# Will this change to a Trainium2 kernel pass its check?

The kernel runs 3 model parts in a row (w2v, aftf, olmo1) on the 8 cores of one Trainium2 chip. It is written with Tile and Bass and kept as a source tree under src/, which a build step joins into one file. The check builds it, runs it in the instruction-level simulator with the race detector on, and compares the outputs with a reference. The source before the change passes.

## The change

~~~diff
--- a/src/schedule.py
+++ b/src/schedule.py
@@ -35,35 +35,37 @@
         w2v_enter.rows_first(K)
         gather(K, "h0_1", "h0_s")
         both = attend.Attend(K, (w2v.A, w2v.B))
-        attend.steps(K, both, 12, qkv.Rest(K, load.project(K) + load.kept(K) + load.after(K) + load.up(K)), head=lambda s: w2v_enter.tiles(K, s))
+        rest = qkv.Rest(K, load.project(K) + load.kept(K) + load.after(K) + load.up(K))
+        attend.steps(K, both, 12, rest, head=lambda s: w2v_enter.tiles(K, s))
         scatter(K, "mixA_d", "mixA_s")
-        attend.steps(K, both, 5, kept=attend.FLIPS)
+        attend.steps(K, both, 5, rest, kept=attend.FLIPS)
         project.matmuls(K, A, aftf_load.rows(K) + olmo1_load.gate_up(K, "up00"))
         project.statistics(K, A)
         project.norm(K, A)
         project.columns(K, A)
         gather(K, "hA_d", "hA_s")
         project.bias(K, A)
-        attend.steps(K, both, 9)
-        scatter(K, "mixB_d", "mixB_s")
+        attend.steps(K, both, 7)
         tables.load(K, ACTF.Gelu_apprx_tanh)
         mlp.run(K, A, range(4), loads=load.down(K) + olmo1_load.vectors(K) + aftf_load.positions(K) + olmo1_load.gate_up(K, "up01"))
         mlp.run(K, A, downs=range(4))
         scatter(K, "pA_d0", "pA_s0")
         mlp.run(K, A, downs=range(4, 8))
         pA = scatter(K, "pA_d1", "pA_s1", later=True)
-        project.matmuls(K, B)
-        project.statistics(K, B)
+        attend.steps(K, both, 4)
         aftf_load.columns(K)
         pA()
+        scatter(K, "mixB_d", "mixB_s")
     with exchange.round_of(K, 5, "x1_d", "hB_d", "mix2_d", "h2_d0", "h2_d1"):
         finish.run(K, A, ("stg2", 0), aftf_load.early(K) + aftf_load.after(K))
         enter.run(K, a["yA"])
         project.columns(K, aftf_groups.ENTER)
         x1 = gather(K, "x1_d", "x1_s", later=True)
+        project.matmuls(K, B)
+        near.weigh(K)
+        project.statistics(K, B)
         project.norm(K, B)
         project.columns(K, B)
-        near.weigh(K)
         near.flip(K)
         olmo1_load.cast(K)
         x1()
--- a/src/w2v/attend.py
+++ b/src/w2v/attend.py
@@ -12,7 +12,7 @@
         yield q - g.spans[b][0], q // 256, q % 256 // 32, (stop - q) // 32
         q = stop
 FLIPS = (4, 6)
-BREAK = 2
+BREAK = 4
 class Attend:
     def __init__(self, K, groups):
         self.K, self.s, self.i = K, None, 0
--- a/src/w2v/enter.py
+++ b/src/w2v/enter.py
@@ -42,10 +42,13 @@
         s.last(s.pe, a["rows0"], a["rows1"], a["ones"], a["ident"], a["xe1"], a["h0_0"], a["wk1"], a["xt0"], a["xt1"], a.pair[2])
         s.last(s.pool, st, a["power"])
         s.free(normal[-1], a["xt0"], a["xt1"], a["xt2"], a["xt3"])
+        s.free(sums, a["sq"], a["xt3"], a["xt4"])
+        for mark in done[0]:
+            s.free(mark, a["h0_0"], a.pair[0])
         for e in (s.act, s.dve):
-            s.last(e, a["h0_0"], a["vec0"], st, a.pair[0], a.pair[3])
+            s.last(e, a["vec0"], st, a.pair[3])
         s.last(s.dve, a["vec1"])
-        s.last(s.act, a["sq"], a["xt3"], a["xt4"], a.pair[2])
+        s.last(s.act, a.pair[2])
 def tiles(K, s):
     nc, a, st = K.nc, K.A, K.A["st1"]
     third = norms.rstd(s, nc, st[:, 4:5, :], EPS, a["power"][:, 0:1], norms.moments(s, nc, st[:, 4, :], D))
--- a/src/w2v/plan.py
+++ b/src/w2v/plan.py
@@ -52,7 +52,7 @@
     "bd1": (68 * KB, (96, 1024), BF16, 0, 13),
     "st1": (62 * KB + 512, (128, 6, 16), F32, 0, 1),
     "stg1": (197 * KB + 768, (128, 2, 16), F32, 4, 13),
-    "att1": (63 * KB, (128, 22, 4), F32, 2, 6),
+    "att1": (63 * KB, (128, 24, 4), F32, 2, 6),
     "zg": (64 * KB, (96, 1024), BF16, 4, 7),
 }
 
--- a/src/w2v/qkv.py
+++ b/src/w2v/qkv.py
@@ -38,9 +38,9 @@
 def parity(cols, odd):
     return cols.rearrange("p (i two) -> p i two", two=2)[:, :, odd]
 class Rest:
-    CHUNKS = {2: (1, 1), 3: (1, 1), 4: (1, 1), 5: (2, 1), 6: (1, 1), 7: (1, 0), 8: (1, 1), 9: (1, 1), 10: (1, 0), 11: (1, 0)}
+    CHUNKS = {2: (1, 1), 3: (1, 1), 4: (1, 1), 5: (2, 1), 6: (1, 1), 7: (1, 0), 12: (3, 0), 13: (0, 1), 14: (0, 1), 15: (0, 1)}
     WARM = {0: 3, 1: 3, 2: 1}
-    NEEDS = (5, 10, 11)
+    NEEDS = (5, 11, 12)
     def __init__(self, K, loads):
         self.K, self.h0, self.h1, self.marks, self.loads = K, K.A["h0_0"], K.A["h0_1"], [], loads
         self.free = {5: [], 7: []}
@@ -52,14 +52,10 @@
         n = self.CHUNKS.get(i, (0, 0))[place]
         for _ in range(n):
             next(self.pieces)
-        if n:
-            s.last(s.pe, self.h0, self.h1, *(K.A[f"w{n}1"] for n in "qkv"))
-            for e in (s.act, s.dve):
-                s.last(e, K.A.pair[2], K.A.pair[3])
         if place and i in self.WARM:
             warm.matmuls(K, K.A.bank(5), self.WARM[i])
             s.last(s.pe, K.A["ident"], K.A.pair[2])
-    def project(self, bank, cols, w, tokens, by, last=True):
+    def project(self, bank, cols, w, tokens, by, block=1):
         ps = self.K.A.bank(bank)[:, cols]
         self.s.pe.wait(*self.free[bank])
         for k in range(8):
@@ -67,8 +63,10 @@
             if k < 7 and k % by == by - 1:
                 yield
         self.full = self.s.pe.tick(step)
+        self.s.last(self.s.pe, self.K.A[w], self.K.A[f"h0_{block}"])
     def ready(self, bank, mark):
         self.free[bank] = [mark]
+        self.s.last(mark[0], self.K.A.pair[bank // 2])
         self.marks.append(mark)
     def all(self):
         K, h0, h1 = self.K, self.h0, self.h1
@@ -98,7 +96,7 @@
         s.last(s.act, vT)
         self.ready(7, valued(K, s, s.act, 5, 5, ps, s.pe.tick(step)))
         yield
-        yield from self.project(7, slice(0, 320), "wq1", lambda k: parity(h0[:, k, :], 0), 3)
+        yield from self.project(7, slice(0, 320), "wq1", lambda k: parity(h0[:, k, :], 0), 3, block=0)
         self.ready(7, queries(K, self.s, "B", 0, 320, seven[:, 0:320], self.full))
         yield
         yield from self.project(7, slice(0, 192), "wq1", lambda k: self.some(k, 0), 8)
~~~

## Review

The diff moves the chunks of Rest and replaces its per-step last marks with marks inside project and ready. This read of src/w2v/qkv.py, from the hunk around class Rest, asks what each piece of the generator reads and writes, and what NEEDS and CHUNKS decide.

~~~text
$ cat -n src/w2v/qkv.py | sed -n '1,80p'
1	from src.common import warm
2	from src.common.types import ACTF, ALU
3	from src.w2v.config import BLOCK
4	from src.w2v.load import BK, BQ
5	def features(K, ps, w, cols):
6	    for k in range(8):
7	        step = K.nc.tensor.matmul(ps, lhsT=K.A[w][:, k, :], rhs=cols(k), start=k == 0, stop=k == 7)
8	    return step
9	def values(K, ps, cols):
10	    for k in range(8):
11	        step = K.nc.tensor.matmul(ps, lhsT=cols(k), rhs=K.A["wv1"][:, k, :], start=k == 0, stop=k == 7)
12	    return step
13	def zeros(K):
14	    for e in range(2):
15	        K.nc.gpsimd.memset(K.A[f"kT{e}"][64 - 64 * e : 128 - 64 * e, :], 0.0)
16	def keys(K, s, clock, c, n, ps, full):
17	    nc = K.nc
18	    clock.wait(full)
19	    for e in range(2):
20	        kT, rows = K.A[f"kT{e}"], slice(64 * e, 64 * e + 64)
21	        out, bias = kT[rows, c : c + n], K.A["vec0"][rows, BK : BK + 1]
22	        if clock is s.act:
23	            step = nc.scalar.activation(out=out, in_=ps[rows, :], func=ACTF.Identity, bias=bias)
24	        else:
25	            step = nc.vector.tensor_scalar(out=out, in0=ps[rows, :], scalar1=bias, scalar2=None, op0=ALU.add)
26	        s.last(clock, kT, K.A["vec0"])
27	    return clock.tick(step)
28	def queries(K, s, g, c, n, ps, full):
29	    q, b = K.A["q" + g], K.A["vec0"][:, BQ : BQ + 1]
30	    s.dve.wait(full)
31	    s.last(s.dve, q, K.A["vec0"])
32	    return s.dve.tick(K.nc.vector.tensor_scalar(out=q[:, c : c + n], in0=ps, scalar1=b, scalar2=0.125, op0=ALU.add, op1=ALU.mult))
33	def valued(K, s, clock, t, n, ps, full):
34	    clock.wait(full)
35	    s.last(clock, K.A["v"])
36	    copy = K.nc.scalar.copy if clock is s.act else K.nc.vector.tensor_copy
37	    return clock.tick(copy(K.A["v"][:, t : t + n, :], ps.rearrange("p (t f) -> p t f", f=128)))
38	def parity(cols, odd):
39	    return cols.rearrange("p (i two) -> p i two", two=2)[:, :, odd]
40	class Rest:
41	    CHUNKS = {2: (1, 1), 3: (1, 1), 4: (1, 1), 5: (2, 1), 6: (1, 1), 7: (1, 0), 8: (1, 1), 9: (1, 1), 10: (1, 0), 11: (1, 0)}
42	    WARM = {0: 3, 1: 3, 2: 1}
43	    NEEDS = (5, 10, 11)
44	    def __init__(self, K, loads):
45	        self.K, self.h0, self.h1, self.marks, self.loads = K, K.A["h0_0"], K.A["h0_1"], [], loads
46	        self.free = {5: [], 7: []}
47	        self.pieces = self.all()
48	    def go(self, s, i, place):
49	        K, self.s = self.K, s
50	        if not place and i in self.NEEDS:
51	            s.pe.wait(*self.marks)
52	        n = self.CHUNKS.get(i, (0, 0))[place]
53	        for _ in range(n):
54	            next(self.pieces)
55	        if n:
56	            s.last(s.pe, self.h0, self.h1, *(K.A[f"w{n}1"] for n in "qkv"))
57	            for e in (s.act, s.dve):
58	                s.last(e, K.A.pair[2], K.A.pair[3])
59	        if place and i in self.WARM:
60	            warm.matmuls(K, K.A.bank(5), self.WARM[i])
61	            s.last(s.pe, K.A["ident"], K.A.pair[2])
62	    def project(self, bank, cols, w, tokens, by, last=True):
63	        ps = self.K.A.bank(bank)[:, cols]
64	        self.s.pe.wait(*self.free[bank])
65	        for k in range(8):
66	            step = self.K.nc.tensor.matmul(ps, lhsT=self.K.A[w][:, k, :], rhs=tokens(k), start=k == 0, stop=k == 7)
67	            if k < 7 and k % by == by - 1:
68	                yield
69	        self.full = self.s.pe.tick(step)
70	    def ready(self, bank, mark):
71	        self.free[bank] = [mark]
72	        self.marks.append(mark)
73	    def all(self):
74	        K, h0, h1 = self.K, self.h0, self.h1
75	        first, rest = (lambda k: h1[:, :, 80 * k : 80 * k + 64]), (lambda k: h1[:, :, 80 * k + 64 : 80 * k + 80])
76	        five, seven = K.A.bank(5), K.A.bank(7)
77	        yield from self.project(7, slice(0, 512), "wk1", first, 2)
78	        K.stream.put(K, self.s, self.loads, self.full)
79	        self.ready(7, keys(K, self.s, self.s.act, BLOCK, 512, seven, self.full))
80	        yield
~~~

Lines 77 to 80 show the first projection, wk1 into bank 7, drawn in several pieces, with a load put after it; NEEDS at line 51 waits on the whole list of marks. The generator continues past line 80. This read asks which piece falls to each next call, so that the new CHUNKS can be counted out.

~~~text
$ cat -n src/w2v/qkv.py | sed -n '80,135p'
80	        yield
81	        yield from self.project(5, slice(0, 128), "wk1", rest, 8)
82	        yield
83	        yield from self.project(5, slice(128, 320), "wq1", lambda k: self.some(k, 1), 8)
84	        keys(K, self.s, self.s.dve, BLOCK + 512, 128, five[:, 0:128], self.full)
85	        self.ready(5, queries(K, self.s, "A", 320, 192, five[:, 128:320], self.full))
86	        yield
87	        yield from self.project(7, slice(0, 512), "wv1", first, 2)
88	        self.transposed(7, seven, 0, 512)
89	        yield
90	        yield from self.project(5, slice(0, 128), "wv1", rest, 8)
91	        self.transposed(5, five[:, 0:128], 512, 128)
92	        yield
93	        s, vT, ps = self.s, K.A["vT"], K.A.half(7)[:, 0:640]
94	        s.pe.wait(*self.free[5], *self.free[7])
95	        for t in range(5):
96	            step = K.nc.tensor.transpose(ps[:, 128 * t : 128 * t + 128], vT[:, 128 * t : 128 * t + 128], K.A["ident"][:, :])
97	        s.last(s.pe, vT, K.A["ident"])
98	        s.last(s.act, vT)
99	        self.ready(7, valued(K, s, s.act, 5, 5, ps, s.pe.tick(step)))
100	        yield
101	        yield from self.project(7, slice(0, 320), "wq1", lambda k: parity(h0[:, k, :], 0), 3)
102	        self.ready(7, queries(K, self.s, "B", 0, 320, seven[:, 0:320], self.full))
103	        yield
104	        yield from self.project(7, slice(0, 192), "wq1", lambda k: self.some(k, 0), 8)
105	        yield
106	        yield from self.project(7, slice(192, 320), "wq1", lambda k: h1[:, 6:8, 80 * k : 80 * k + 64], 8)
107	        yield
108	        yield from self.project(7, slice(320, 448), "wq1", rest, 8)
109	        self.ready(7, queries(K, self.s, "B", 320, 448, seven[:, 0:448], self.full))
110	        yield
111	    def some(self, k, odd):
112	        return self.h1[:, 0:6, 80 * k : 80 * k + 64].rearrange("p r (i two) -> p r i two", two=2)[:, :, :, odd]
113	    def transposed(self, bank, ps, c, n):
114	        self.s.act.wait(self.full)
115	        self.ready(bank, self.s.act.tick(self.K.nc.scalar.copy(self.K.A["vT"][:, c : c + n], ps)))
~~~

Lines 77 to 110 give eighteen pieces: 1-4 keys, 5-6 keys and queries A, 7-12 values, 13-15 queries B 0:320, 16-18 queries B 320:768. With the new CHUNKS, piece 15 falls in step 12 place 0 and piece 18 in step 15 place 1, after the last NEEDS. This read of src/w2v/attend.py asks when a step reads qB and what wait stands before it.

~~~text
$ cat -n src/w2v/attend.py | sed -n '1,80p'
1	from src.common.section import section
2	from src.common.types import ACTF, ALU, AX
3	from src.w2v.config import BLOCK
4	from src.w2v.load import BV
5	def units(g, b):
6	    q0, n = g.spans[b]
7	    return [(g, b, e, q0 + 128 * i, 128 * i) for i in range(n // 128) for e in range(2)] + [(g, b, None, q0 + n - 64, n - 64)]
8	def pieces(g, b):
9	    q, end = g.spans[b][0], sum(g.spans[b])
10	    while q < end:
11	        stop = min(end, (q // 256 + 1) * 256)
12	        yield q - g.spans[b][0], q // 256, q % 256 // 32, (stop - q) // 32
13	        q = stop
14	FLIPS = (4, 6)
15	BREAK = 2
16	class Attend:
17	    def __init__(self, K, groups):
18	        self.K, self.s, self.i = K, None, 0
19	        first, second = ([u for b in range(2) for u in units(g, b)] for g in groups)
20	        self.todo = first + [None] * BREAK + second
21	        self.exps, self.scaled, self.flipped, self.copied, self.mixed = [], [], [], [], []
22	    def into(self, s):
23	        self.s = s
24	    def ends(self, i):
25	        if not 0 <= i < len(self.todo) or not self.todo[i]:
26	            return False
27	        after = self.todo[i + 1] if i + 1 < len(self.todo) else None
28	        return not after or after[:2] != self.todo[i][:2]
29	    def at(self, i):
30	        return self.todo[i] if 0 <= i < len(self.todo) else None
31	    def step(self, rest=None):
32	        K, s, i, n = self.K, self.s, self.i, len(self.todo)
33	        if self.at(i - 4):
34	            self.copied.append(copy(K, s, self.todo[i - 4], i - 4, *self.flipped[i - 4]))
35	        elif 0 <= i - 4 < n:
36	            self.copied.append(self.copied[-1])
37	        if rest:
38	            rest.go(s, i, 0)
39	        if self.at(i):
40	            self.exps.append(weigh(K, s, self.todo[i], i, self.exps[-2:-1], [m for m, _ in self.flipped[i - 4 : i - 3]]))
41	        elif i < n:
42	            self.exps.append(self.exps[-1])
43	        if rest:
44	            rest.go(s, i, 1)
45	        if self.at(i - 3):
46	            self.flipped.append(flip(K, s, i - 3, FLIPS[(i - 3) % 2], self.scaled[i - 3], self.copied[-2:-1]))
47	        elif 0 <= i - 3 < n:
48	            self.flipped.append((self.flipped[-1][0], FLIPS[(i - 3) % 2]))
49	        if self.at(i - 1):
50	            self.scaled.append(scale(K, s, i - 1, self.exps[i - 1]))
51	        elif 0 <= i - 1 < n:
52	            self.scaled.append(self.scaled[-1])
53	        if self.ends(i - 4):
54	            self.mixed.append(mix(K, s, *self.todo[i - 4][:2], self.copied[-2:], self.mixed[-1:]))
55	        self.i += 1
56	def weigh(K, s, unit, i, pair_free, p_free):
57	    nc, a = K.nc, K.A
58	    g, b, e, q0, _ = unit
59	    q, pair, p, att = a["q" + g.name], a.pair[i % 2], a[f"p{i % 4}"], a["att1"]
60	    st = att[:, i, :]
61	    s.pe.wait(*pair_free)
62	    for half in range(2):
63	        c = BLOCK * b + 320 * half
64	        for e1 in (0, 1) if e is None else (e,):
65	            rows, kT = slice(64 * e1, 64 * e1 + 64), a[f"kT{e1}"]
66	            out, cols = (pair[rows, half, 0:320], slice(q0, q0 + 64)) if e is None else (pair[:, half, 0:320], slice(q0, q0 + 128))
67	            step = nc.tensor.matmul(out, lhsT=q[:, cols], rhs=kT[:, c : c + 320], start=True, stop=True)
68	    s.dve.wait(s.pe.tick(step))
69	    top = s.dve.tick(nc.vector.tensor_reduce(out=st[:, 0:1], in_=pair[:, :, 0:320], axis=AX.XY, op=ALU.max, negate=True))
70	    s.act.wait(top, *p_free)
71	    out = p[:, :].rearrange("p (h c) -> p h c", h=2)
72	    s.last(s.pe, q, a["kT0"], a["kT1"])
73	    s.last(s.act, pair, att, p)
74	    return s.act.tick(nc.scalar.activation(out=out, in_=pair[:, :, 0:320], func=ACTF.Exp, bias=st[:, 0:1], scale=1.0, accum_out=st[:, 1:2]))
75	def scale(K, s, i, ready):
76	    nc, p, att = K.nc, K.A[f"p{i % 4}"], K.A["att1"]
77	    st = att[:, i, :]
78	    s.dve.wait(ready)
79	    s.dve.wait(s.dve.tick(nc.vector.reciprocal(st[:, 2:3], st[:, 1:2])))
80	    s.last(s.dve, p, att)
~~~

Lines 37 to 40 run rest.go before weigh, and weigh waits only on exps two steps back before reading q at line 67. If B starts at step 12, its queries are written there with no visible PE wait. Other open hazards: pair banks at new steps, h0_0 and wq1 release, mixB order. This read asks how steps opens sections and uses kept.

~~~text
$ cat -n src/w2v/attend.py | sed -n '80,150p'
80	    s.last(s.dve, p, att)
81	    return s.dve.tick(nc.vector.tensor_scalar(out=p[:, :], in0=p[:, :], scalar1=st[:, 2:3], scalar2=None, op0=ALU.mult))
82	def flip(K, s, i, bank, ready, bank_free):
83	    nc, p, ps = K.nc, K.A[f"p{i % 4}"], K.A.half(bank)
84	    s.pe.wait(ready, *bank_free)
85	    for r in range(5):
86	        step = nc.tensor.transpose(ps[:, 128 * r : 128 * r + 128], p[:, 128 * r : 128 * r + 128], K.A["ident"][:, :])
87	    s.last(s.pe, p, K.A["ident"], K.A.pair[bank // 2])
88	    return s.pe.tick(step), bank
89	def copy(K, s, unit, i, ready, bank):
90	    nc, a = K.nc, K.A
91	    _, b, e, _, c = unit
92	    cols = a.half(bank)[:, 0:640].rearrange("p (r t) -> p r t", r=5)
93	    clock, put = (s.dve, nc.vector.tensor_copy) if i % 4 == 3 else (s.act, nc.scalar.copy)
94	    clock.wait(ready)
95	    for e1 in (0, 1) if e is None else (e,):
96	        pT, n = a[f"pT{2 * b + e1}"], 64 if e is None else 128
97	        step = put(pT[:, :, c : c + n], cols[:, :, 64 * e1 : 64 * e1 + 64] if e is None else cols)
98	        s.last(clock, pT, a.pair[bank // 2])
99	    return clock.tick(step)
100	def mix(K, s, g, b, ready, bank_free):
101	    nc, a, n = K.nc, K.A, g.spans[b][1]
102	    out, mixed = a.bank(5)[:, 0:n], a[f"mix{g.name}_s"]
103	    s.pe.wait(*ready, *bank_free)
104	    for r in range(5):
105	        for e in range(2):
106	            rows, pT = slice(64 * e, 64 * e + 64), a[f"pT{2 * b + e}"]
107	            step = nc.tensor.matmul(out[rows, :], lhsT=a["v"][:, 5 * b + r, rows], rhs=pT[:, r, 0:n], start=r == 0, stop=r == 4)
108	            s.last(s.pe, pT, a["v"])
109	    s.dve.wait(s.pe.tick(step))
110	    for c, h, s0, ns in pieces(g, b):
111	        dst, src = mixed[:, s0 : s0 + ns, 32 * h : 32 * h + 32], out[:, c : c + 32 * ns].rearrange("p (s i) -> p s i", i=32)
112	        step = nc.vector.tensor_scalar(out=dst, in0=src, scalar1=a["vec1"][:, BV : BV + 1], scalar2=None, op0=ALU.add)
113	    s.last(s.dve, mixed, a["vec1"], a.pair[2])
114	    return s.dve.tick(step)
115	def steps(K, attend, n, rest=None, kept=FLIPS[:1], head=None):
116	    with section(K, f"attend{attend.i}") as s:
117	        if head:
118	            head(s)
119	        attend.into(s)
120	        for _ in range(n):
121	            attend.step(rest)
122	    assert len(attend.copied) == len(attend.flipped) or attend.flipped[-1][1] in kept, "the transposes of a paused unit would be lost"
~~~

The step code calls s.last, wait and tick through a section object; section is imported at line 1 of src/w2v/attend.py. This grep asks where section and its clocks are defined and whether wait is a true semaphore wait.

~~~text
$ grep -rnE 'def |class |wait_ge|then_inc|sem' src/common/section.py
3:def whole(t):
5:class Clock:
6:    def __init__(self, section, engine, sem):
7:        self.section, self.engine, self.sem, self.n, self.seen = section, engine, sem, 0, {}
8:    def tick(self, step):
9:        step.then_inc(self.sem, 1)
12:    def wait(self, *marks):
16:                self.engine.wait_ge(clock.sem, n)
17:class Section:
18:    def __init__(self, nc, sems, done):
21:        self.clocks = [Clock(self, getattr(nc, e), sem) for e, sem in zip(ENGINES, sems)]
23:    def free(self, mark, *tensors):
24:        self.done.setdefault((mark[0].sem, mark[1]), []).extend(map(whole, tensors))
25:    def last(self, clock, *tensors):
28:    def close(self):
33:                self.done.setdefault((c.sem, c.n), [])
35:def section(K, name):
38:        s = Section(K.nc, K.sems, done)
~~~

Line 116 of src/w2v/attend.py shows that each steps call opens its own section, so the 12-step section ends before step 12. The grep puts the real wait_ge at line 16 of src/common/section.py. This read asks what wait does with marks from a closed section, and what orders instructions inside one section.

~~~text
$ cat -n src/common/section.py | sed -n '1,60p'
1	from contextlib import contextmanager
2	ENGINES = ("tensor", "scalar", "vector", "gpsimd")
3	def whole(t):
4	    return t[tuple(slice(None) for _ in t.shape)]
5	class Clock:
6	    def __init__(self, section, engine, sem):
7	        self.section, self.engine, self.sem, self.n, self.seen = section, engine, sem, 0, {}
8	    def tick(self, step):
9	        step.then_inc(self.sem, 1)
10	        self.n += 1
11	        return self, self.n
12	    def wait(self, *marks):
13	        for clock, n in marks:
14	            if clock.section is self.section and self.seen.get(clock, 0) < n:
15	                self.seen[clock] = n
16	                self.engine.wait_ge(clock.sem, n)
17	class Section:
18	    def __init__(self, nc, sems, done):
19	        self.done, self.at_end, self.loads = done, {}, {}
20	        self.sp = Clock(self, nc.sync, None)
21	        self.clocks = [Clock(self, getattr(nc, e), sem) for e, sem in zip(ENGINES, sems)]
22	        self.pe, self.act, self.dve, self.pool = self.clocks
23	    def free(self, mark, *tensors):
24	        self.done.setdefault((mark[0].sem, mark[1]), []).extend(map(whole, tensors))
25	    def last(self, clock, *tensors):
26	        for t in tensors:
27	            self.at_end[clock, t.name] = t
28	    def close(self):
29	        for (clock, _), t in self.at_end.items():
30	            self.free((clock, clock.n), t)
31	        for c in self.clocks:
32	            if c.n:
33	                self.done.setdefault((c.sem, c.n), [])
34	@contextmanager
35	def section(K, name):
36	    done = {}
37	    with K.nc.named_scope(name), K.tc.tile_critical(name=name, done=done):
38	        s = Section(K.nc, K.sems, done)
39	        yield s
40	        s.close()
~~~

Lines 14 to 16 show that wait skips marks of a closed section, and lines 23 to 33 file tensors in done under a semaphore and a count, through free and at close; inside one section these lines show no automatic ordering. So at step 12 the NEEDS wait covers nothing. This grep asks what docs say of tile_critical ordering, the race detector and unwritten reads, since that decides the result name.

~~~text
$ grep -rnE 'tile_critical|[Rr]ace detect|race_detect|uninitiali[sz]ed|unwritten' docs
(library or docs, not printed)
~~~

Line 118 of docs/trainium-docs/programming-models/02-tile.md says that Tile puts no waits of its own between the instructions of a critical section's body. So qB at step 12 depends on explicit waits. From the plan.py hunk, this read of src/w2v/plan.py asks where qB, wq1, h0_0, h0_1 and att1 lie, who shares their bytes, and until which round.

~~~text
$ cat -n src/w2v/plan.py | sed -n '1,75p'
1	from src.common.types import BF16, F32
2	KB = 1024
3	PLAN = {
4	    **{f"xt{t}": ((46 + 2 * t) * KB, (128, 1024), BF16, 0, 0) for t in range(5)},
5	    "xe1": (56 * KB, (80, 1024), BF16, 0, 0),
6	    "sq": (33 * KB, (128, 4, 1024), BF16, 0, 0),
7	    "h0_s": (58 * KB, (128, 8, 80), BF16, 0, 1),
8	    "h0_0": (0, (128, 8, 640), BF16, 0, 2),
9	    "h0_1": (10 * KB, (128, 8, 640), BF16, 0, 2),
10	    "wq1": (121 * KB, (128, 8, 128), BF16, 0, 2),
11	    "wk1": (123 * KB, (128, 8, 128), BF16, 0, 2),
12	    "wv1": (125 * KB, (128, 8, 128), BF16, 0, 2),
13	    "vT": (190 * KB, (128, 640), BF16, 1, 2),
14	    "qA": (135 * KB, (128, 512), BF16, 0, 6),
15	    "qB": (136 * KB, (128, 768), BF16, 0, 6),
16	    "kT0": (137 * KB + 512, (128, 1280), BF16, 0, 5),
17	    "kT1": (159 * KB, (128, 1280), BF16, 0, 5),
18	    "v": (140 * KB, (128, 10, 128), BF16, 0, 6),
19	    "p0": (142 * KB + 512, (128, 640), BF16, 2, 6),
20	    "p1": (142 * KB + 1792, (128, 640), BF16, 2, 6),
21	    "p2": (142 * KB + 3072, (128, 640), BF16, 2, 6),
22	    "p3": (142 * KB + 4352, (128, 640), BF16, 2, 6),
23	    **{f"pT{i}": ((181 * KB, 147 * KB + 512)[i // 2] + 4480 * (i % 2), (128, 5, 448), BF16, 2, 6) for i in range(4)},
24	    "wo1": (70 * KB, (128, 8, 1024), BF16, 0, 7),
25	    "wup1": (86 * KB, (128, 8, 512), BF16, 0, 9),
26	    "wdn1": (94 * KB, (128, 4, 1024), BF16, 0, 11),
27	    "xA": (102 * KB, (64, 1024), F32, 0, 8),
28	    "xB": (106 * KB, (96, 1024), F32, 0, 13),
29	    "xAb": (110 * KB, (64, 1024), BF16, 0, 5),
30	    "xBb": (112 * KB, (96, 1024), BF16, 0, 7),
31	    "mixA_s": (114 * KB, (128, 8, 64), BF16, 2, 4),
32	    "mixA_d": (115 * KB, (128, 8, 64), BF16, 0, 4),
33	    "mixB_s": (116 * KB, (128, 8, 96), BF16, 3, 7),
34	    "mixB_d": (117 * KB + 512, (128, 8, 96), BF16, 0, 7),
35	    "hA_s": (121 * KB, (128, 8, 64), BF16, 4, 6),
36	    "hB_s": (122 * KB, (128, 8, 96), BF16, 7, 9),
37	    "hA_d": (127 * KB, (128, 8, 512), BF16, 0, 6),
38	    "hB_d": (143 * KB, (128, 8, 768), BF16, 7, 9),
39	    "hidA": (159 * KB, (128, 4, 512), BF16, 6, 6),
40	    "hidB": (159 * KB, (128, 4, 768), BF16, 9, 11),
41	    **{f"pA_s{h}": (165 * KB + 4096 * h, (128, 8, 256), BF16, 6, 8) for h in range(2)},
42	    **{f"pA_d{h}": (173 * KB + 4096 * h, (128, 8, 256), BF16, 0, 8) for h in range(2)},
43	    **{f"pB_s{h}": (181 * KB + 6144 * h, (128, 8, 384), BF16, 11, 13) for h in range(2)},
44	    **{f"pB_d{h}": (143 * KB + 6144 * h, (128, 8, 384), BF16, 11, 13) for h in range(2)},
45	    "yA": (193 * KB, (64, 1024), BF16, 8, 10),
46	    "yB": (195 * KB, (96, 1024), BF16, 13, 14),
47	    "rows0": (22 * KB, (1, 2304), BF16, 0, 0),
48	    "rows1": (27 * KB, (1, 2688), BF16, 0, 1),
49	    "vec0": (198 * KB + 576, (128, 18), F32, 0, 2),
50	    "vec1": (197 * KB, (128, 40), F32, 0, 13),
51	    "bo1": (66 * KB, (1, 1024), BF16, 0, 7),
52	    "bd1": (68 * KB, (96, 1024), BF16, 0, 13),
53	    "st1": (62 * KB + 512, (128, 6, 16), F32, 0, 1),
54	    "stg1": (197 * KB + 768, (128, 2, 16), F32, 4, 13),
55	    "att1": (63 * KB, (128, 22, 4), F32, 2, 6),
56	    "zg": (64 * KB, (96, 1024), BF16, 4, 7),
57	}
~~~

Lines 15 and 10 place qB at 136 KB from phase 0 and wq1 at 121 KB to phase 2, where hA_s follows in phase 4; line 55 places att1 at 63 KB with 22 slots of 16 bytes, which the diff makes 24, still below 64 KB. No other entry here lies on qB's bytes. This grep asks how lib reports a read of SBUF before its write against a race.

~~~text
$ grep -rnE '[Uu]ninit|[Uu]nwritten|never written|RaceCondition|DataRace|RaceError|class .*Race|def .*race' lib/concourse
(library or docs, not printed)
~~~

The grep pointed to lib/concourse/race_detector.pyi line 41 for race exceptions, without showing when they are raised against an unwritten read. From that file this grep asks whether detection happens while instructions run and which exception belongs to unordered SBUF accesses, or reads of bytes that nothing wrote.

~~~text
$ grep -rnE 'reads? .*(before|never|nothing|not).*(writ|initial)|race detector.*(first|before|after|order|raises|stops|runs)|NaN.*(fill|memory|start)|(uninit|garbage|poison)' docs
(library or docs, not printed)
~~~

Those doc lines did not show whether unwritten SBUF or the race is reported first for unordered SBUF accesses. The earlier lib grep pointed to lib/concourse/race_detector.pyi lines 41 to 54. This read asks at which moment the detector examines an access and how it treats a read ahead of its write.

~~~text
$ cat -n lib/concourse/race_detector.pyi | sed -n '1,80p'
(library or docs, not printed)
~~~

The stub lines did not show when an access is examined or how an early read is treated; they import memory_access_tracker and bass_interp_rust. This grep asks whether the interpreter stubs show a check on reads of uninitialised or stale bytes, since the step 12 read of qB could be reported as that instead of as a race.

~~~text
$ grep -rnE 'uninit|not been written|never been written|stale|check_nan|require_finite|fill_nan|poison|race_detect[a-z_]*( *=|:)' lib/concourse/bass_interp_rust.pyi
(library or docs, not printed)
~~~

The stub grep showed a check on uninitialized reads, on by default, and, at line 1012 of lib/concourse/bass_interp_rust.pyi, a test of whether an allocation's memory begins as poison; it did not show whether the check covers SBUF or precedes the race report. Step 12 reads qB without a wait on its writer. The question for the run is which report comes first.

## Verdict

1. BREAK 4 moves group B's first unit from step 10 to step 12, if group A has eight units as att1's 22 slots suggest (spans were not read). Lines 77-110 of qkv.py give 18 pieces; both CHUNKS tables ask for 18.
2. Before, piece 15 (line 102, DVE writes qB 0:320) ran at step 9, and NEEDS 10 made PE wait on its mark before weigh.
3. Now pieces 13, 14 and 15 run inside go(12, 0), after the NEEDS 12 wait. That wait sees only marks of the closed 12-step section, which section.py line 14 skips.
4. attend.py line 40 then runs weigh(12): line 61 waits on exps of step 10, also an old section's mark, and line 67 reads qB on PE. Tile puts no waits of its own between the instructions of one section's body. DVE must first wait for PE's tick (qkv.py line 30), so PE likely reads qB first, still unwritten; plan.py line 15 shows qB alone on its bytes in that table.
5. Piece 18 at step 15 precedes block 1 at step 17. att1 closes: 63 KB plus 24 times 16 bytes stays below 64 KB.
6. Open, unread: h0_0 and wq1 release, enter.py marks, project.matmuls and near.weigh order, mixB queue order.
7. The step 12 read weighs most: a bad read, with a data race report as the alternative.

Forecast: bad read.

## The check

~~~text
tile_stack_w2v_aftf_olmo1.py: 39 modules, 1448 lines
E   concourse.bass_interp.WorkerFailure: Worker process crashed during simulation: 1 (exit code 1), 2 (exit code 1), 3 (exit code 1), 4 (exit code 1), 5 (exit code 1), 6 (exit code 1), 7 (exit code 1), 8 (exit code 1)
E   Worker 1 raised RuntimeError: Attempt to read data for sbuf tensor timed_kernel/qB_114 (id: 27) accessed memory that's uninitialized [len(self.mem_ids) = 154]
E   caused by RuntimeError: in instruction I-950: OpDebugInfo(OpDebugInfoData { op_name: None, tensorizer_id: None, filename: Some("tile_stack_w2v_aftf_olmo1.py"), lineno: Some(925), bass_funcname: Some("w2v_attend__weigh"), kernel_name: Some("test_tile_stack_w2v_aftf_olmo1:timed_kernel/attend12"), 
E   (The other workers' errors are in this exception's `raised`, and on stderr.)
1 failed
~~~

## Finding the cause

The run names qB uninitialized at weigh in attend12, as the unordered step 12 read would give. From that message this read of the changed src/w2v/qkv.py asks where the NEEDS wait now stands against the pieces.

~~~text
$ cat -n src/w2v/qkv.py | sed -n '40,72p'
40	class Rest:
41	    CHUNKS = {2: (1, 1), 3: (1, 1), 4: (1, 1), 5: (2, 1), 6: (1, 1), 7: (1, 0), 12: (3, 0), 13: (0, 1), 14: (0, 1), 15: (0, 1)}
42	    WARM = {0: 3, 1: 3, 2: 1}
43	    NEEDS = (5, 11, 12)
44	    def __init__(self, K, loads):
45	        self.K, self.h0, self.h1, self.marks, self.loads = K, K.A["h0_0"], K.A["h0_1"], [], loads
46	        self.free = {5: [], 7: []}
47	        self.pieces = self.all()
48	    def go(self, s, i, place):
49	        K, self.s = self.K, s
50	        if not place and i in self.NEEDS:
51	            s.pe.wait(*self.marks)
52	        n = self.CHUNKS.get(i, (0, 0))[place]
53	        for _ in range(n):
54	            next(self.pieces)
55	        if place and i in self.WARM:
56	            warm.matmuls(K, K.A.bank(5), self.WARM[i])
57	            s.last(s.pe, K.A["ident"], K.A.pair[2])
58	    def project(self, bank, cols, w, tokens, by, block=1):
59	        ps = self.K.A.bank(bank)[:, cols]
60	        self.s.pe.wait(*self.free[bank])
61	        for k in range(8):
62	            step = self.K.nc.tensor.matmul(ps, lhsT=self.K.A[w][:, k, :], rhs=tokens(k), start=k == 0, stop=k == 7)
63	            if k < 7 and k % by == by - 1:
64	                yield
65	        self.full = self.s.pe.tick(step)
66	        self.s.last(self.s.pe, self.K.A[w], self.K.A[f"h0_{block}"])
67	    def ready(self, bank, mark):
68	        self.free[bank] = [mark]
69	        self.s.last(mark[0], self.K.A.pair[bank // 2])
70	        self.marks.append(mark)
71	    def all(self):
72	        K, h0, h1 = self.K, self.h0, self.h1
~~~

Lines 50 to 54 show that the NEEDS wait stands before the pieces, so at step 12 it misses the mark that piece 15 appends. The question for this run is whether the check passes when PE waits after the pieces of place 0.

Worker 1 names tensor qB, read uninitialized in weigh inside attend12, on source that now runs pieces 13, 14 and 15 in step 12 place 0. Rest.go waits first, at lines 50-51 of src/w2v/qkv.py, and draws the pieces at lines 53-54. The mark of the DVE write of qB 0:320 (piece 15) is appended after that wait, and the earlier marks belong to the closed section, which Clock.wait skips. weigh then waits on an exps mark of the earlier section, also skipped, so PE reads qB at line 67 of src/w2v/attend.py while DVE has not yet written it. The new CHUNKS and NEEDS entries for step 12 set it off: in the source before the change piece 15 ran at step 9 and NEEDS 10 waited one step later.

~~~diff
--- a/src/w2v/qkv.py
+++ b/src/w2v/qkv.py
@@ -47,11 +47,11 @@
         self.pieces = self.all()
     def go(self, s, i, place):
         K, self.s = self.K, s
-        if not place and i in self.NEEDS:
-            s.pe.wait(*self.marks)
         n = self.CHUNKS.get(i, (0, 0))[place]
         for _ in range(n):
             next(self.pieces)
+        if not place and i in self.NEEDS:
+            s.pe.wait(*self.marks)
         if place and i in self.WARM:
             warm.matmuls(K, K.A.bank(5), self.WARM[i])
             s.last(s.pe, K.A["ident"], K.A.pair[2])
~~~

The uninitialized read of qB should go, since PE waits for the DVE mark of piece 15 before weigh at step 12; steps 5 and 11 keep their marks. The check likely passes; the release of h0_0 and wq1 and the moved mixB calls were not read and remain the risk.

~~~text
tile_stack_w2v_aftf_olmo1.py: 39 modules, 1448 lines
E   concourse.bass_interp.WorkerFailure: Worker process crashed during simulation: 1 (exit code 1), 2 (exit code 1), 3 (exit code 1), 4 (exit code 1), 5 (exit code 1), 6 (exit code 1), 7 (exit code 1)
E   Worker 1 raised RuntimeError: Attempt to read data for sbuf tensor timed_kernel/xBb_132 (id: 45) accessed memory that's potentially conflicting with
E     - timed_kernel/xC_181 (debug: Some(OpDebugInfo(OpDebugInfoData { op_name: None, tensorizer_id: None, filename: Some("tile_stack_w2v_aftf_olmo1.py"), lineno: Some(415), bass_funcname: Some("common_arena__Arena.__init__"), kernel_name: Some("test_tile_stack_w2v_aftf_olmo1:timed_kernel"), 
E    [len(self.mem_ids) = 154]
E   caused by RuntimeError: in instruction I-1699: OpDebugInfo(OpDebugInfoData { op_name: None, tensorizer_id: None, filename: Some("tile_stack_w2v_aftf_olmo1.py"), lineno: Some(595), bass_funcname: Some("common_project__statistics"), kernel_name: Some("test_tile_stack_w2v_aftf_olmo1:timed_kernel/stats_xB"), 
E   (The other workers' errors are in this exception's `raised`, and on stderr.)
1 failed
~~~

The run no longer names qB; statistics of B now reads xBb after xC took its bytes. From src/w2v/plan.py line 30, xBb at 112 KB ends in phase 7. This grep asks where xC lies and from which phase, and who writes xC.

~~~text
$ grep -rnE '\bxC\b|"xC|xBb|x\{|\bxb\b' src
src/common/project.py:21:    x, xb, sc = a[p.x], a[p.xb], a[p.scratch][0:T, p.row, :]
src/common/project.py:25:            s.dve.wait(s.dve.tick(nc.vector.tensor_tensor(out=x[:, cols], in0=xb[:, cols], in1=ps[0:T, :], op=ALU.add)))
src/common/project.py:29:        s.last(s.dve, x, xb)
src/aftf/groups.py:4:PROJECT = SimpleNamespace(T=MINE, mix="mix2_d", w="wo2", bias_row=None, halves=(0, 2), xb="xC", x="xC", z="zg2", scratch="stg2", row=1, eps=EPS, after="bd2")
src/aftf/groups.py:8:        wdn="wdn2", ps=f"p2_{h}_s", pd=f"p2_{h}_d", x="xC", y="y2",
src/aftf/plan.py:22:    "xC": (110 * KB, (64, 1024), F32, 8, 15),
src/aftf/enter.py:12:        s.pool.tick(nc.gpsimd.tensor_tensor(out=a["xC"][:, :], in0=x[:, :], in1=a["bo2"][:, :], op=ALU.add))
src/aftf/enter.py:14:        s.last(s.pool, x, a["xC"], a["bo2"], a["power"])
src/w2v/groups.py:7:        T=g.mine, mix=f"mix{n}_d", w="wo1", bias_row="bo1", halves=((0, 2), (6, 7))["AB".index(n)], xb=f"x{n}b", x="x" + n, z="zg", h=f"h{n}_s", scratch="stg1", row="AB".index(n), vec="vec1", gain=GM, bias=BM, eps=EPS,
src/w2v/plan.py:30:    "xBb": (112 * KB, (96, 1024), BF16, 0, 7),
src/w2v/attend.py:102:    out, mixed = a.bank(5)[:, 0:n], a[f"mix{g.name}_s"]
src/w2v/load.py:27:        t = K.A[f"x{g.name}b"]
~~~

The message names Arena.__init__ for xC and statistics for the reader. This grep asks which lines of src/common/project.py touch tiles by name, since those in matmuls and statistics are accesses that moved with the two calls for B.

~~~text
$ grep -rnE . src/common/project.py
1:from src.common import norms
2:from src.common.section import section
3:from src.common.types import ACTF, ALU
4:def matmuls(K, p, loads=()):
5:    nc, a, T = K.nc, K.A, p.T
6:    mix, w = a[p.mix], a[p.w]
7:    with section(K, "project_" + p.x) as s:
8:        for half, bank in enumerate(p.halves):
9:            ps, cols = a.bank(bank)[0:T, :], slice(512 * half, 512 * half + 512)
10:            if p.bias_row:
11:                nc.tensor.matmul(ps, lhsT=a["ones"][0:1, 0:T], rhs=a[p.bias_row][0:1, cols], start=True, stop=False)
12:                s.last(s.pe, a["ones"], a[p.bias_row])
13:            for r in range(8):
14:                mm = nc.tensor.matmul(ps, lhsT=mix[:, r, :], rhs=w[:, r, cols], start=r == 0 and not p.bias_row, stop=r == 7)
15:                if half == r == 0:
16:                    K.stream.put(K, s, loads, s.pe.tick(mm))
17:            s.free(s.pe.tick(mm), a.pair[bank // 2])
18:        s.last(s.pe, mix, w)
19:def statistics(K, p):
20:    nc, a, T = K.nc, K.A, p.T
21:    x, xb, sc = a[p.x], a[p.xb], a[p.scratch][0:T, p.row, :]
22:    with section(K, "stats_" + p.x) as s:
23:        for half, bank in enumerate(p.halves):
24:            ps, cols = a.bank(bank), slice(512 * half, 512 * half + 512)
25:            s.dve.wait(s.dve.tick(nc.vector.tensor_tensor(out=x[:, cols], in0=xb[:, cols], in1=ps[0:T, :], op=ALU.add)))
26:            s.last(s.dve, a.pair[bank // 2])
27:            ready = s.dve.tick(nc.vector.bn_stats(out=sc[:, 2 + 6 * half : 8 + 6 * half], in_=x[:, cols]))
28:        norms.rstd(s, nc, sc, p.eps, a["power"][0:T, 0:1], norms.mean_var(s, nc, sc, ready))
29:        s.last(s.dve, x, xb)
30:        s.last(s.pool, a["power"], a[p.scratch])
31:def norm(K, p):
32:    nc, a, T = K.nc, K.A, p.T
33:    x, z, sc = a[p.x], a[p.z], a[p.scratch][0:T, p.row, :]
34:    with section(K, "norm_" + p.x) as s:
35:        s.dve.tick(norms.normalize(nc, z[0:T, :], x[:, :], sc))
36:        s.last(s.dve, x, z, a[p.scratch])
37:def bias(K, p):
38:    x, after = K.A[p.x], K.A[p.after]
39:    with section(K, "bias_" + p.x) as s:
40:        s.pool.tick(K.nc.gpsimd.tensor_tensor(out=x[:, :], in0=x[:, :], in1=after[0 : p.T, :], op=ALU.add))
(61 lines in all)
~~~

The grep for xC shows it at 110 KB, 64 by 1024 F32, so 4096 bytes to 114 KB, from phase 8, written by enter.py line 12; xBb's 112 KB lies inside. This read of src/aftf/plan.py asks which other tiles from phase 8 cover wo1, bo1, zg or mixB_d, and where 2 KB stay free.

~~~text
$ cat -n src/aftf/plan.py | sed -n '1,60p'
1	from src.common.types import BF16, F32
2	KB = 1024
3	PLAN = {
4	    "pos": (42 * KB, (128, 4, 512), BF16, 6, 9),
5	    "nearT": (156 * KB + 256, (128, 1280), BF16, 0, 10),
6	    "wq2": (22 * KB, (128, 8, 128), BF16, 8, 10),
7	    "wk2": (24 * KB, (128, 8, 128), BF16, 8, 10),
8	    "wv2": (20 * KB, (128, 8, 128), BF16, 8, 10),
9	    "wup2": (26 * KB, (128, 8, 512), BF16, 8, 14),
10	    "wdn2": (34 * KB, (128, 4, 1024), BF16, 8, 14),
11	    "wo2": (70 * KB, (128, 8, 1024), BF16, 8, 12),
12	    "x1_s": (123 * KB + 512, (128, 8, 64), BF16, 8, 10),
13	    "x1_d": (135 * KB, (128, 8, 512), BF16, 7, 10),
14	    "heT": (62 * KB, (128, 512), BF16, 10, 10),
15	    "hvT": (63 * KB, (128, 512), BF16, 10, 10),
16	    "sig": (64 * KB, (128, 512), BF16, 10, 10),
17	    "heN": (65 * KB, (128, 4, 128), BF16, 10, 10),
18	    "hvN": (66 * KB, (128, 4, 128), BF16, 10, 10),
19	    "rden": (114 * KB, (128, 512), F32, 10, 10),
20	    "mix2_s": (119 * KB, (128, 8, 64), BF16, 10, 12),
21	    "mix2_d": (120 * KB, (128, 8, 64), BF16, 10, 12),
22	    "xC": (110 * KB, (64, 1024), F32, 8, 15),
23	    "zg2": (205 * KB, (64, 1024), BF16, 8, 15),
24	    **{f"h2_s{h}": (124 * KB + 512 + 512 * h, (128, 8, 32), BF16, 12, 14) for h in range(2)},
25	    **{f"h2_d{h}": ((127 + 4 * h) * KB, (128, 8, 256), BF16, 10, 14) for h in range(2)},
26	    **{f"hid2_{h}": ((155 + 2 * h) * KB, (128, 4, 256), BF16, 14, 14) for h in range(2)},
27	    **{f"p2_{h}_s{j}": ((165 + 8 * h + 2 * j) * KB, (128, 8, 128), BF16, 14, 15) for h in range(2) for j in range(2)},
28	    **{f"p2_{h}_d{j}": ((169 + 8 * h + 2 * j) * KB, (128, 8, 128), BF16, 10, 15) for h in range(2) for j in range(2)},
29	    "y2": (42 * KB, (64, 1024), BF16, 15, 17),
30	    "bo2": (199 * KB, (64, 1024), BF16, 5, 8),
31	    "bd2": (201 * KB, (64, 1024), BF16, 5, 15),
32	    "vec2": (197 * KB + 160, (128, 40), F32, 0, 15),
33	    "rows2": (32 * KB + 256, (1, 4992), BF16, 1, 7),
34	    "stg2": (197 * KB + 512, (128, 3, 16), F32, 4, 15),
35	    "negmax": (198 * KB + 512, (128, 8), F32, 0, 10),
36	    "bkrow": (198 * KB + 128, (1, 128), BF16, 0, 10),
37	}
~~~

This read, of src/schedule.py around the changed hunk, follows from the order of enter.run, project.matmuls and project.statistics in the diff. It asks what stands between enter.run and the statistics of B now.

~~~text
$ cat -n src/schedule.py | sed -n '25,90p'
25	def stages(K):
26	    a, load_ = K.A, K.stream.issue
27	    A, B, (C, D), P = GROUP["A"], GROUP["B"], aftf_groups.STRIPES, aftf_groups.PROJECT
28	    load_(K, "first", load.first(K))
29	    load.entered(K)
30	    consts.make(K)
31	    qkv.zeros(K)
32	    load_(K, "late_rows", load.late_rows(K))
33	    K.read_rank()
34	    with exchange.round_of(K, 6, "h0_1", "mixA_d", "mixB_d", "hA_d", "pA_d0", "pA_d1"):
35	        w2v_enter.rows_first(K)
36	        gather(K, "h0_1", "h0_s")
37	        both = attend.Attend(K, (w2v.A, w2v.B))
38	        rest = qkv.Rest(K, load.project(K) + load.kept(K) + load.after(K) + load.up(K))
39	        attend.steps(K, both, 12, rest, head=lambda s: w2v_enter.tiles(K, s))
40	        scatter(K, "mixA_d", "mixA_s")
41	        attend.steps(K, both, 5, rest, kept=attend.FLIPS)
42	        project.matmuls(K, A, aftf_load.rows(K) + olmo1_load.gate_up(K, "up00"))
43	        project.statistics(K, A)
44	        project.norm(K, A)
45	        project.columns(K, A)
46	        gather(K, "hA_d", "hA_s")
47	        project.bias(K, A)
48	        attend.steps(K, both, 7)
49	        tables.load(K, ACTF.Gelu_apprx_tanh)
50	        mlp.run(K, A, range(4), loads=load.down(K) + olmo1_load.vectors(K) + aftf_load.positions(K) + olmo1_load.gate_up(K, "up01"))
51	        mlp.run(K, A, downs=range(4))
52	        scatter(K, "pA_d0", "pA_s0")
53	        mlp.run(K, A, downs=range(4, 8))
54	        pA = scatter(K, "pA_d1", "pA_s1", later=True)
55	        attend.steps(K, both, 4)
56	        aftf_load.columns(K)
57	        pA()
58	        scatter(K, "mixB_d", "mixB_s")
59	    with exchange.round_of(K, 5, "x1_d", "hB_d", "mix2_d", "h2_d0", "h2_d1"):
60	        finish.run(K, A, ("stg2", 0), aftf_load.early(K) + aftf_load.after(K))
61	        enter.run(K, a["yA"])
62	        project.columns(K, aftf_groups.ENTER)
63	        x1 = gather(K, "x1_d", "x1_s", later=True)
64	        project.matmuls(K, B)
65	        near.weigh(K)
66	        project.statistics(K, B)
67	        project.norm(K, B)
68	        project.columns(K, B)
69	        near.flip(K)
70	        olmo1_load.cast(K)
71	        x1()
72	        gather(K, "hB_d", "hB_s")
73	        project.bias(K, B)
74	        warm.run(K, 5)
75	        mix.run(K, aftf_load.late(K) + olmo1_load.gate_up(K, "gate00"))
76	        scatter(K, "mix2_d", "mix2_s")
77	        fold = olmo1_fold.Fold(K, 0)
78	        olmo1_fold.steps(K, fold, 8)
79	        mlp.run(K, B, (0, 1))
80	        project.matmuls(K, P, aftf_load.mlp(K) + olmo1_load.gate_up(K, "gate01"))
81	        project.statistics(K, P)
82	        project.norm(K, P)
83	        mlp.run(K, B, (2,))
84	        for p in (C, D):
85	            project.columns(K, p)
86	            gather(K, p.hd, p.h)
87	        project.bias(K, P)
88	        olmo1_fold.steps(K, fold)
89	        mlp.run(K, B, (3,), (0, 1), dve=False)
90	    with exchange.round_of(K, 7, "p2_0_d0", "p2_0_d1", "z3_d", "pB_d0", "pB_d1", "y0_root", "y1_root0"):
~~~

Lines 60 to 66 show finish.run with the early and after loads, then enter.run, then matmuls of B. src/aftf/plan.py puts wo2 at 70 KB on wo1's bytes. From those names this read of src/aftf/load.py asks whether wo2 or anything else over xBb, wo1, bo1 or mixB_d is in those loads.

~~~text
$ cat -n src/aftf/load.py | sed -n '1,60p'
1	from src.aftf.config import BA, BK, BM, BQ, BUP, BV, GA, GM
2	from src.common import vectors
3	from src.common.section import section
4	from src.common.stream import blocked, folded
5	ROW = {"g_a": 0, "b_a": 1024, "g_m": 2048, "b_m": 3072, "b_mup": 4096, "b_q": 4608, "b_k": 4736, "b_v": 4864}
6	COLUMNS = ((GA, 0, 8, 8), (BA, 1024, 8, 8), (GM, 2048, 8, 8), (BM, 3072, 8, 8), (BUP, 4096, 1, 4), (BQ, 4608, 1, 1), (BK, 4736, 1, 1), (BV, 4864, 1, 1))
7	def rows(K):
8	    return [vectors.row(K, "rows2", "aftf_" + n, c) for n, c in ROW.items()]
9	def columns(K):
10	    nc, a = K.nc, K.A
11	    with section(K, "vectors_aftf") as s:
12	        ps, c = a.bank(5)[:, 0:39], ROW["b_k"]
13	        s.dve.wait(s.pe.tick(vectors.flip(K, ps, a["rows2"], COLUMNS)))
14	        nc.vector.tensor_copy(a["bkrow"][:, :], a["rows2"][:, c : c + 128])
15	        s.dve.tick(nc.vector.tensor_copy(a["vec2"][:, 0:39], ps))
16	        s.last(s.pe, a["rows2"], a["ones"])
17	        s.last(s.dve, a["rows2"], a["bkrow"], a["vec2"], a.pair[2])
18	def after(K):
19	    return [(K.A[n], K.A[n][:, :], K.ins["aftf_" + src][:].unsqueeze(0).broadcast_to([64, 1024])) for n, src in (("bo2", "b_o"), ("bd2", "b_mdown"))]
20	def positions(K):
21	    return [blocked(K, "pos", "aftf_pos")]
22	def early(K):
23	    return [folded(K, f"w{n}2", "aftf_w_" + n) for n in "kvq"]
24	def mlp(K):
25	    return [folded(K, "wup2", "aftf_w_mup"), blocked(K, "wdn2", "aftf_w_mdown")]
26	def late(K):
27	    return [blocked(K, "wo2", "aftf_w_o")]
~~~

That read shows early holds wk2, wv2, wq2 and after holds bo2, bd2; wo2 sits in late, after the statistics. So xBb is the tile there that loses bytes. In the printed plans 163 to 165 KB lie empty until hidB in phase 9. This grep asks which olmo1 tiles lie near those bytes and when.

~~~text
$ grep -rnE 'KB.*(F32|BF16|FP8|F8|U8|I32|dt)' src/olmo1
src/olmo1/plan.py:7:    **{n: (o * KB, (128, 8, 512), BF16, *SPAN[n]) for n, o in AT.items()},
src/olmo1/plan.py:8:    **{n: (o * KB, (128, 2, 2048), BF16, since, 17) for n, (o, since) in DOWN.items()},
src/olmo1/plan.py:9:    **{f"ft0{i}": ((16 + i) * KB, (128, 512), BF16, 6, 12) for i in range(3)},
src/olmo1/plan.py:10:    **{f"ft1{i}": ((102 + i) * KB, (128, 512), BF16, 9, 16) for i in range(3)},
src/olmo1/plan.py:11:    "z3_s": (67 * KB, (128, 8, 32), BF16, 15, 16),
src/olmo1/plan.py:12:    "z3_d": (135 * KB, (128, 8, 256), BF16, 11, 16),
src/olmo1/plan.py:13:    **{f"hid3_s{q}": ((62 + q) * KB, (128, 2, 256), BF16, 16, 17) for q in range(4)},
src/olmo1/plan.py:14:    "sg0": (193 * KB, (128, 256), F32, 16, 16),
src/olmo1/plan.py:15:    "sg1": (194 * KB, (128, 256), F32, 16, 16),
src/olmo1/plan.py:16:    "y1T": (66 * KB, (128, 256), BF16, 15, 17),
src/olmo1/plan.py:17:    "p3_s0": (102 * KB, (128, 8, 384), BF16, 17, 17),
src/olmo1/plan.py:18:    "p3_s1": (114 * KB, (128, 8, 128), BF16, 17, 17),
src/olmo1/plan.py:19:    "p3_d0": (127 * KB, (128, 8, 384), BF16, 16, 17),
src/olmo1/plan.py:20:    "p3_d1": (133 * KB, (128, 8, 128), BF16, 16, 17),
src/olmo1/plan.py:21:    "y3T0": (67 * KB, (128, 384), BF16, 17, 17),
src/olmo1/plan.py:22:    "y3T1": (66 * KB + 512, (128, 128), BF16, 17, 17),
src/olmo1/plan.py:23:    "y3_0": (121 * KB, (32, 1536), BF16, 17, 17),
src/olmo1/plan.py:24:    "y3_1": (124 * KB, (32, 512), BF16, 17, 17),
src/olmo1/plan.py:25:    "vec3": (197 * KB + 320, (128, 16), F32, 0, 15),
src/olmo1/plan.py:26:    "vec3_b": (197 * KB + 384, (128, 16), BF16, 0, 5),
~~~

The grep shows no olmo1 tile at 163 KB by a literal, while lines 7 and 8 of src/olmo1/plan.py take offsets from AT and DOWN. From those lines this read asks whether any gate, up or down weight lies over 163 to 165 KB up to phase 9.

~~~text
$ cat -n src/olmo1/plan.py | sed -n '1,8p'
1	from src.common.types import BF16, F32
2	KB = 1024
3	AT = {"gate00": 0, "gate01": 8, "up00": 46, "up01": 54, "gate10": 16, "gate11": 86, "up10": 8, "up11": 54}
4	SPAN = {"gate00": (3, 15), "up00": (3, 15), "gate01": (3, 12), "up01": (3, 11), "gate10": (13, 16), "up10": (13, 16), "gate11": (13, 16), "up11": (12, 16)}
5	DOWN = {"dn00": (70, 13), "dn01": (78, 13), "dn10": (165, 16), "dn11": (26, 16)}
6	PLAN = {
7	    **{n: (o * KB, (128, 8, 512), BF16, *SPAN[n]) for n, o in AT.items()},
8	    **{n: (o * KB, (128, 2, 2048), BF16, since, 17) for n, (o, since) in DOWN.items()},
~~~

This look follows from near.weigh now standing between project.matmuls(B) and project.statistics(B), while B's halves are banks 6 and 7 in src/w2v/groups.py line 7. It asks which banks the near code in src/aftf uses.

~~~text
$ grep -rnE 'bank\(|half\(|pair\[|\.pair' src/aftf/near.py
24:            ps = a.half(6 + r % 2)
31:        s.last(s.dve, nearT, a.pair[3])
~~~

No AT or DOWN entry covers 163 to 165 KB before phase 16. The grep shows banks 6 and 7 at src/aftf/near.py line 24, without telling which function holds it. This read asks whether weigh or flip does, as weigh now runs before the statistics of B.

~~~text
$ cat -n src/aftf/near.py | sed -n '1,40p'
1	from src.common.section import section
2	from src.common.types import ACTF, ALU, AX
3	def columns(r):
4	    start = (0, 512, 896, 1152)[r]
5	    return slice(start, start + 512 - 128 * r)
6	def weigh(K):
7	    nc, a = K.nc, K.A
8	    pos, m = a["pos"], a["negmax"]
9	    with section(K, "near") as s:
10	        for t in range(4):
11	            s.act.wait(s.dve.tick(nc.vector.tensor_reduce(out=m[:, t : t + 1], in_=pos[:, t, :], axis=AX.X, op=ALU.max, negate=True)))
12	            ready = s.act.tick(nc.scalar.activation(out=pos[:, t, :], in_=pos[:, t, :], func=ACTF.Exp, bias=m[:, t : t + 1], scale=1.0))
13	            diag = pos[:, t, 128 * t : 128 * t + 128]
14	            s.pool.wait(ready)
15	            s.pool.tick(nc.gpsimd.affine_select(out=diag, in_=diag, pattern=[[-1, 128]], compare_op=ALU.is_ge, fill=0.0, base=0, channel_multiplier=1))
16	        s.last(s.act, m)
17	        s.last(s.pool, pos)
18	def flip(K):
19	    nc, a = K.nc, K.A
20	    pos, nearT = a["pos"], a["nearT"]
21	    with section(K, "near_flip") as s:
22	        emptied = []
23	        for r in range(4):
24	            ps = a.half(6 + r % 2)
25	            s.pe.wait(*emptied[r - 2 : r - 1])
26	            for t in range(r, 4):
27	                step = nc.tensor.transpose(ps[:, 128 * t : 128 * t + 128], pos[:, t, 128 * r : 128 * r + 128], a["ident"][:, :])
28	            s.dve.wait(s.pe.tick(step))
29	            emptied.append(s.dve.tick(nc.vector.tensor_copy(nearT[:, columns(r)], ps[:, 128 * r : 512])))
30	        s.last(s.pe, pos, a["ident"])
31	        s.last(s.dve, nearT, a.pair[3])
~~~

Lines 6 to 17 show that weigh touches no PSUM bank; banks 6 and 7 belong to flip, after the statistics of B. The question for this run is whether moving xBb to 163 KB, away from xC, lets the statistics read its own bytes.

The message names statistics of xB, which reads xBb and finds bytes last written through xC. src/w2v/plan.py line 30 puts xBb at 112 KB, 2 KB long; src/aftf/plan.py line 22 puts xC at 110 KB, 4096 bytes per partition, so up to 114 KB. enter.run writes xC (src/aftf/enter.py line 12). Before the change project.statistics(K, B) ran in the preceding round, ahead of enter.run; now src/schedule.py runs it at line 66, after enter.run at line 61, so xBb must outlive its planned phase 7 and xC has already overwritten it. In the three plans that were read, 163 to 165 KB is used by hidB (159 to 165 KB, phase 9), which mlp.run on B likely writes at line 79.

~~~diff
--- a/src/w2v/plan.py
+++ b/src/w2v/plan.py
@@ -27,7 +27,7 @@
     "xA": (102 * KB, (64, 1024), F32, 0, 8),
     "xB": (106 * KB, (96, 1024), F32, 0, 13),
     "xAb": (110 * KB, (64, 1024), BF16, 0, 5),
-    "xBb": (112 * KB, (96, 1024), BF16, 0, 7),
+    "xBb": (163 * KB, (96, 1024), BF16, 0, 8),
     "mixA_s": (114 * KB, (128, 8, 64), BF16, 2, 4),
     "mixA_d": (115 * KB, (128, 8, 64), BF16, 0, 4),
     "mixB_s": (116 * KB, (128, 8, 96), BF16, 3, 7),
~~~

xBb then shares no byte with xC and its reader comes before hidB takes 163 KB, so the statistics of B likely read valid data and the check likely passes. Tiles placed outside the three plans were not read and could still lie at 163 KB.

~~~text
tile_stack_w2v_aftf_olmo1.py: 39 modules, 1448 lines
Relative error of output 0 in the simulator: 3.680e-03
Relative error of output 1 in the simulator: 4.888e-03
Relative error of output 2 in the simulator: 5.939e-03
1 passed
~~~

The fix was run again with one part left out at a time (lines of the changed kernel):
- src/w2v/plan.py:30: needed; without it: E   concourse.bass_interp.WorkerFailure: Worker process crashed during simulation: 1 (exit code 1), 3 (exit code 1), 4 (exit code 1), 5 (exit code 1), 6 (exit code 1), 7 (exit code 1), 8 (exit code 1)
- src/w2v/qkv.py:50: not needed, the check passes without it.
- src/w2v/qkv.py:55: needed; without it: E   concourse.bass_interp.WorkerFailure: Worker process crashed during simulation: 1 (exit code 1), 2 (exit code 1), 3 (exit code 1), 4 (exit code 1), 5 (exit code 1), 6 (exit code 1), 7 (exit code 1)

What is left of the fix, which passes:

~~~diff
--- a/src/w2v/plan.py
+++ b/src/w2v/plan.py
@@ -27,7 +27,7 @@
     "xA": (102 * KB, (64, 1024), F32, 0, 8),
     "xB": (106 * KB, (96, 1024), F32, 0, 13),
     "xAb": (110 * KB, (64, 1024), BF16, 0, 5),
-    "xBb": (112 * KB, (96, 1024), BF16, 0, 7),
+    "xBb": (163 * KB, (96, 1024), BF16, 0, 8),
     "mixA_s": (114 * KB, (128, 8, 64), BF16, 2, 4),
     "mixA_d": (115 * KB, (128, 8, 64), BF16, 0, 4),
     "mixB_s": (116 * KB, (128, 8, 96), BF16, 3, 7),
--- a/src/w2v/qkv.py
+++ b/src/w2v/qkv.py
@@ -52,6 +52,8 @@
         n = self.CHUNKS.get(i, (0, 0))[place]
         for _ in range(n):
             next(self.pieces)
+        if not place and i in self.NEEDS:
+            s.pe.wait(*self.marks)
         if place and i in self.WARM:
             warm.matmuls(K, K.A.bank(5), self.WARM[i])
             s.last(s.pe, K.A["ident"], K.A.pair[2])
~~~

## Why

The change fails in two places. In src/w2v/qkv.py, go(12, 0) made PE wait before it drew pieces 13 to 15, so that wait missed the mark of the DVE write of qB 0:320; the first run named qB uninitialized at weigh in attend12. In src/schedule.py, statistics of B came after enter.run, which writes xC at 110 to 114 KB over xBb at 112 KB; the second run named that conflict. With a wait after the pieces and xBb at 163 KB the check passed; without either one it crashed.

The first try counted only the release of h0_0 and wq1 and the moved mixB calls as remaining risk; the overlap of xBb and xC stopped it.

In these runs the reads of qB and xBb held where PE's wait followed the append of piece 15's mark, and where statistics of B preceded enter.run or xBb lay apart from xC.

Read before the verdict: src/w2v/qkv.py:1-80, src/w2v/qkv.py:80-135, src/w2v/attend.py:1-80, src/w2v/attend.py:80-150, src/common/section.py:1-60, src/w2v/plan.py:1-75, lib/concourse/race_detector.pyi:1-80.
